# Will this change to a Trainium2 kernel pass its check?

The kernel runs 3 model parts in a row (pythia, phi, minicpm) on the 8 cores of one Trainium2 chip. It is written with Tile and Bass and kept as a source tree under src/, which a build step joins into one file. The check builds it, runs it in the instruction-level simulator with the race detector on, and compares the outputs with a reference. The source before the change passes.

## The change

~~~diff
--- a/src/main.py
+++ b/src/main.py
@@ -22,7 +22,7 @@
     "phi.sum1 minicpm.att0",
     "minicpm.att1 phi.end1 phi.store0",
     "minicpm.att2",
-    "minicpm.values phi.store1 minicpm.mix minicpm.x2",
+    "minicpm.values minicpm.mix minicpm.x2 phi.store1",
     "minicpm.ffn minicpm.output phi.closed",
 )
 def input_shard_spec():
--- a/src/minicpm/attention.py
+++ b/src/minicpm/attention.py
@@ -79,8 +79,8 @@
         out = k.ctxt[:, n, 2 * pair : 2 * pair + 2, :]
         k.mul("v", out, context_bank(k, pair)[:, n], k.rsb[pair][:])
 def att0(k):
+    receive_queries(k, k.wait("queries", k.qe[:].rearrange("p n i m -> p (n i m)")))
     new_latent(k)
-    receive_queries(k, k.wait("queries", k.qe[:].rearrange("p n i m -> p (n i m)")))
     rope_scores(k, 0)
     new_latent_norm(k)
     rot_evacuations(k, 1, "aa")
@@ -101,19 +101,19 @@
         maximum(k, 1, g)
     negated_max(k, 1)
 def att2(k):
-    for groups in ((0, 1), (2, 3)):
+    for groups, engines in (((0, 1), "aa"), ((2, 3), "vv")):
         weight_transposes(k, 0, groups)
-        weight_evacuations(k, 0, groups, "vv")
+        weight_evacuations(k, 0, groups, engines)
+        for s in range(2):
+            context(k, 0, s, groups)
     softmax_sums(k, 0)
     for g in range(4):
         pair_exponentials(k, 1, g)
     new_exponential(k, 1)
-    for groups in ((0, 1), (2, 3)):
-        for s in range(2):
-            context(k, 0, s, groups)
     new_context(k, 0)
     spread_reciprocals(k, 0)
     weight_transposes(k, 1, (0, 1))
+    k.wait("weights")
     weight_evacuations(k, 1, (0, 1), "vv")
     normalize_context(k, 0)
     context(k, 1, 0, (0, 1))
--- a/src/minicpm/cache.py
+++ b/src/minicpm/cache.py
@@ -56,7 +56,7 @@
 def new_latent_norm(k):
     for pair in range(2):
         k.dve.tensor_reduce(k.ssq[:, pair : pair + 1], _new_rows(k, pair)[:, C + ROT :], AX.X, ALU.add)
-    inverse_rms(k, k.rst[:], k.ssq[:], C, EPS)
+    inverse_rms(k, k.rst[:], k.ssq[:], C, EPS, by_exp=True)
     for pair in range(2):
         latent, factor = _new_rows(k, pair)[:, 0:C], k.rst[:, pair : pair + 1]
         k.dve.scalar_tensor_tensor(k.nlat[:, pair, 0:C], latent, factor, k.gcb[:], ALU.mult, ALU.mult)
--- a/src/minicpm/config.py
+++ b/src/minicpm/config.py
@@ -29,7 +29,7 @@
 ROW_SIN = ROW_COS + 32
 ROW_END = ROW_SIN + 32
 WARM = {
-    "queries": 2, "before the mix": 8, "mix": 6,
+    "queries": 3, "weights": 1, "before the mix": 8, "mix": 6,
     "x2": 9, "activation": 4, "hid": 1, "shares": 6,
 }
 SHARDS = shards(
--- a/src/minicpm/loads.py
+++ b/src/minicpm/loads.py
@@ -44,7 +44,7 @@
 def down_ends(k):
     rest = load(k.wdr, (k.wdr[:], k.ins["w_down"][KT_F * P :, :]))
     tiles = k.ins["w_down"][0 : KT_F * P, :].rearrange("(p t) n -> p t n", p=P)
-    return [rest, *one_each(k.wdl, lambda n: tiles[:, KT_F - 1, D // 2 * n : D // 2 * n + D // 2])]
+    return [*w_down(k, [0]), rest, *one_each(k.wdl, lambda n: tiles[:, KT_F - 1, D // 2 * n : D // 2 * n + D // 2])]
 def down_late(k):
-    return w_down(k, range(len(DOWN)))
+    return w_down(k, range(1, len(DOWN)))
 
--- a/src/minicpm/plan.py
+++ b/src/minicpm/plan.py
@@ -94,7 +94,7 @@
 BANKS = {
     "whole": (0, 1, 2, 3, 4, 5, 6, 7),
     "wait": {
-        "queries": 0, "before the mix": 5,
+        "queries": 0, "weights": 0, "before the mix": 5,
         "mix": 2, "x2": 0, "activation": 2,
         "hid": 2, "shares": 0,
     },
~~~

## Review

The diff moves the context calls of pair 0 in att2 before softmax_sums, switches evacuation engines to "aa" for groups 0 and 1, and adds a "weights" wait. Starting from the hunk at src/minicpm/attention.py line 79: which tiles and banks do weight_transposes, weight_evacuations, context and softmax_sums touch?

~~~text
$ cat -n src/minicpm/attention.py | sed -n '1,80p'
1	from src.common.base import ALU, CORES, F32, P
2	from src.common.order import free_of
3	from src.common.pe import GROUPS, turn
4	from src.common.softmax import exponentials, negated_max_of, row_max, total_and_inverse
5	from src.minicpm.cache import (
6	    new_context, new_exponential, new_latent, new_latent_columns, new_latent_norm, new_scores, rot_evacuations,
7	)
8	from src.minicpm.config import B, C, H, HL, ROW, SCALE
9	def receive_queries(k, warm):
10	    regions = [k.whole16("received", n)[:, 0 : HL * B] for n in range(3)]
11	    rope, *lat = [region.rearrange("p (h r i) -> p h r i", h=HL, r=CORES) for region in regions]
12	    flat = lambda out: out.rearrange("p r i -> p (r i)")
13	    pairs = [
14	        (flat(rope[rows, h]), k.qrecv[:, ROW * h + C : ROW * h + ROW]) for rows in GROUPS for h in range(HL)
15	    ]
16	    pairs += [
17	        (flat(lat[n][:, h]), k.qrecv[:, ROW * h + P * n : ROW * h + P * n + P]) for n in range(2) for h in range(HL)
18	    ]
19	    turn(k, pairs, k.ident[0:B, 0:B])
20	    for letter, dst, src in (("a", k.qr[:], rope), ("v", k.qe[:, 0], lat[0]), ("a", k.qe[:, 1], lat[1])):
21	        dst = dst[:, :, 0:H].rearrange("p i (h r) -> p i h r", r=CORES)
22	        inst = k.copy(letter, dst, src.rearrange("p h r i -> p i h r"))
23	        free_of(k.tc, inst, warm, "PE runs it ahead of the transposes copied here")
24	def scores_bank(k, pair, g):
25	    return k.whole("scores", [pair, g])
26	def rope_scores(k, pair):
27	    for s in range(2):
28	        i = 2 * pair + s
29	        for g in ((1, 2, 3, 0), (0, 1, 2, 3))[pair]:
30	            rows = GROUPS[g]
31	            keys = k.rott[rows, 4 * i : 4 * i + 4, :].rearrange("p n s -> p (n s)")
32	            k.mm(scores_bank(k, pair, g)[64 * s : 64 * s + 64, :], k.qr[rows, i, :], keys, start=True)
33	def scores(k, pair, g):
34	    for n in range(2):
35	        for s in range(2):
36	            i = 2 * pair + s
37	            k.mm(scores_bank(k, pair, g)[64 * s : 64 * s + 64, :], k.qe[:, n, i, :], k.kt[i][:, g::4, :, n])
38	def maximum(k, pair, g):
39	    row_max(k, k.mx[pair][:, g : g + 1], scores_bank(k, pair, g))
40	def negated_max(k, pair):
41	    negated_max_of(k, k.nb[pair][:], k.mx[pair][:], k.snew[:, pair : pair + 1], SCALE, k.m4[pair][:])
42	def pair_exponentials(k, pair, g):
43	    src = scores_bank(k, pair, g).rearrange("q (b u p) -> q b p u", b=2, u=2)
44	    exponentials(k, k.pm[:, 2 * g : 2 * g + 2], src, k.nb[pair][:], SCALE, sums=k.sums[pair][:, g : g + 1])
45	def softmax_sums(k, pair):
46	    k.dve.tensor_scalar(k.dg[pair][:], k.idp[:], k.sums[pair][:, 4:5], None, ALU.mult)
47	    total_and_inverse(k, k.total[pair][:], k.rs[pair][:], k.sums[pair][:])
48	def weight_bank(k, pair, groups, s):
49	    return k.whole("weights", [(pair, groups[0]), s])
50	def weight_transposes(k, pair, groups):
51	    for g in groups:
52	        for b in (2 * g, 2 * g + 1):
53	            for s in range(2):
54	                rows, col = slice(64 * s, 64 * s + H), H * (b - 2 * groups[0])
55	                words = k.pm[rows, b].rearrange("q p u -> q (p u)").bitcast(F32)
56	                k.tr(weight_bank(k, pair, groups, s)[:, col : col + H], words, k.identf[rows, rows])
57	def weight_evacuations(k, pair, groups, engines):
58	    first, n = 2 * groups[0], 2 * len(groups)
59	    for s in range(2):
60	        dst = k.ptw[pair][:, s, first : first + n].rearrange("p b m u -> p (b m u)").bitcast(F32)
61	        k.copy(engines[s], dst, weight_bank(k, pair, groups, s)[:, 0 : n * H])
62	def context_bank(k, pair):
63	    return k.whole("context", pair)[:, 0 : 4 * H].rearrange("c (k s m) -> c k s m", k=2, s=2)
64	def context(k, pair, s, groups):
65	    ptw, i, out = k.ptw[pair], 2 * pair + s, context_bank(k, pair)
66	    for g in groups:
67	        for b in (2 * g, 2 * g + 1):
68	            for u in range(2):
69	                t = 4 * (2 * (b % 2) + u) + g
70	                for n in range(2):
71	                    start = (s, b, u, n) == (0, 0, 0, 0)
72	                    k.mm(out[:, n, s, :], k.lat[i][:, t, n::2], ptw[:, s, b, :, u], start=start)
73	def spread_reciprocals(k, pair):
74	    out = k.whole("reciprocals", pair)[:, 0:P]
75	    k.tr(out, k.rs[pair][:].to_broadcast([P, P]), k.identf[:])
76	    k.copy("v", k.rsb[pair][:], out.rearrange("c (s m) -> c s m", s=2)[:, :, 0:H])
77	def normalize_context(k, pair):
78	    for n in range(2):
79	        out = k.ctxt[:, n, 2 * pair : 2 * pair + 2, :]
80	        k.mul("v", out, context_bank(k, pair)[:, n], k.rsb[pair][:])
~~~

Lines 48 to 72 of src/minicpm/attention.py show weight and context tiles taken with k.whole, and a start flag set once per pair. Hazards now named: context of pair 0 sharing a PSUM bank with later weights or live scores, the "weights" warm bank 0, and the "queries" bank. From the BANKS hunk in src/minicpm/plan.py: which bank does each tile take?

~~~text
$ cat -n src/minicpm/plan.py | sed -n '62,141p'
62	    "ncol": held([P, 2, 6], "att0"),
63	    "snew": held([P, 2], "att0 att2", F32),
64	    "qe": held([P, 2, BL, 64], "ready att2"),
65	    "qr": held([P, BL, 64], "ready att2"),
66	    **{f"kt{i}": held([P, ST, P, 2], f"keys att{i // 2}") for i in range(BL)},
67	    "rott": held([P, BL * 4, P], "keys att1"),
68	    "pm": held([P, 8, P, 2], "att1 att2"),
69	    **{f"ptw{i}": held([P, 2, 8, H, 2], "att2") for i in range(2)},
70	    **{f"mx{i}": held([P, 4], "att0 att2", F32) for i in range(2)},
71	    **{f"m4{i}": held([P, 1], "att0 att2", F32) for i in range(2)},
72	    **{f"nb{i}": held([P, 1], "att0 att2", F32) for i in range(2)},
73	    **{f"sums{i}": held([P, 5], "att0 att2", F32) for i in range(2)},
74	    **{f"total{i}": held([P, 1], "att0 att2", F32) for i in range(2)},
75	    **{f"rs{i}": held([P, 1], "att0 att2", F32) for i in range(2)},
76	    **{f"rsb{i}": held([P, 2, H], "att0 att2", F32) for i in range(2)},
77	    **{f"dg{i}": held([P, 2, H], "att0 att2") for i in range(2)},
78	    "ctxt": held([P, 2, BL, H], "att0 values"),
79	    "mixrow": held([P, 640], "values ffn"),
80	    "mixt": held([P, 5, 4, B], "mix"),
81	    "part": held([P, NL], "mix ffn"),
82	    "x2s": held([B, KD, B], "mix ffn"),
83	    "h2t": held([P, KD, B], "ffn"),
84	    "sq2": held([P, KD, B], "ffn"),
85	    "sqs": held([P, B], "ffn"),
86	    "r2": held([P, 1], "ffn", F32),
87	    "gz": held([P, 224], "values ffn", F32),
88	    "hid": held([P, 224], "ffn"),
89	    "hidt": held([P, KT_F, B], "ffn"),
90	    "hidr": held([REM, B], "ffn"),
91	    "psend": held([P, CORES, NB], "ffn"),
92	    "fin": held([P, NB], "ffn"),
93	}
94	BANKS = {
95	    "whole": (0, 1, 2, 3, 4, 5, 6, 7),
96	    "wait": {
97	        "queries": 0, "before the mix": 5,
98	        "mix": 2, "x2": 0, "activation": 2,
99	        "hid": 2, "shares": 0,
100	    },
101	    "rows": 0,
102	    "w_uk": (4, 5),
103	    "x": (4, 5),
104	    "rms": 7,
105	    "new": 3,
106	    "queries": 0,
107	    "absorbed": (6, 1),
108	    "rope": 2,
109	    "keys": (0, 5),
110	    "staging": (((4, 3), (6, 1)), ((7, 2), (4, 3)), ((6, 1), (7, 2)), ((4, 3), (6, 1))),
111	    "position": (7, 4),
112	    "columns": 7,
113	    "received": (2, 6, 0),
114	    "scores": ((0, 1, 2, 3), (4, 5, 6, 7)),
115	    "weights": {(0, 0): (0, 1), (0, 2): (2, 3), (1, 0): (1, 3), (1, 2): (4, 5), (1, 3): (1, 3)},
116	    "context": (0, 2),
117	    "reciprocals": (2, 6),
118	    "heads": (0, 1, 2),
119	    "mix": (7, 0, 1, 3, 4),
120	    "w_o": (2, 6),
121	    "x2": (3, 4),
122	    "gate_up": 5,
123	    "squares": 7,
124	    "hid": (0, 1, 3, 4),
125	    "down": (2, 7, 0),
126	    "out": 6,
127	}
~~~

Lines 96 to 117 place context of pair 0 in bank 0, weights (0, 0) in banks 0 and 1, weights (0, 2) in banks 2 and 3, and weights (1, 0) in banks 1 and 3. The change puts the "weights" warm-up in bank 0 between new_context and normalize_context of pair 0. Where are wait, whole, free_of and the tile lookup defined, and where is wait used?

~~~text
$ grep -rnE 'def (wait|whole|whole16|free_of|warm|_bank|bank|context_bank|turn|inverse_rms|held|w_down|psum)\b|k\.wait\(|BANKS|WARM' src
src/pythia/config.py:26:WARM = {"statistics": 100, "second gains": 16}
src/pythia/layer.py:12:    TILES, BANKS, SHARDS, WARM = plan.TILES, plan.BANKS, config.SHARDS, config.WARM
src/pythia/plan.py:50:BANKS = {
src/common/report.py:7:    plans = {"shared": (constants.TILES, {})} | {layer.NAME: (layer.TILES, layer.BANKS) for layer in LAYERS}
src/common/norm.py:21:def inverse_rms(k, out, squares, width, eps, by_exp=False):
src/common/layer.py:28:        return [self.mm(out, zeros(self, P), moving, start=True) for _ in range(self.WARM[wait])]
src/common/arena.py:22:def held(shape, life, dtype=BF16, bufs=1, follows=None):
src/common/arena.py:68:    def bank(self, owner, purpose, at, shape, dtype):
src/common/arena.py:100:    def bank(self, purpose, shape, dtype=F32, at=None):
src/common/order.py:5:def free_of(tc, inst, others, reason):
src/common/pe.py:10:def turn(k, pairs, ident=None):
src/common/program.py:8:        plans = {"shared": (constants.TILES, {})} | {layer.NAME: (layer.TILES, layer.BANKS) for layer in layers}
src/phi/config.py:30:WARM = {}
src/phi/layer.py:73:    TILES, BANKS, SHARDS, WARM = plan.TILES, plan.BANKS, config.SHARDS, config.WARM
src/phi/plan.py:58:BANKS = {
src/phi/loads.py:19:def w_down(k, which):
src/minicpm/mix.py:59:    k.wait("before the mix")
src/minicpm/mix.py:61:    k.wait("mix")
src/minicpm/mix.py:69:    waiting = k.wait("x2")
src/minicpm/config.py:31:WARM = {
src/minicpm/layer.py:27:    TILES, BANKS, SHARDS, WARM = plan.TILES, plan.BANKS, config.SHARDS, config.WARM
src/minicpm/layer.py:54:    def whole(self, purpose, at=None):
src/minicpm/layer.py:56:    def whole16(self, purpose, at=None):
src/minicpm/layer.py:58:    def wait(self, name, moving=None):
src/minicpm/plan.py:94:BANKS = {
src/minicpm/attention.py:62:def context_bank(k, pair):
src/minicpm/attention.py:83:    receive_queries(k, k.wait("queries", k.qe[:].rearrange("p n i m -> p (n i m)")))
src/minicpm/ffn.py:91:    k.wait("activation")
src/minicpm/ffn.py:93:    k.wait("hid")
src/minicpm/ffn.py:96:    k.wait("shares")
src/minicpm/loads.py:31:def w_down(k, which):
~~~

The grep placed the lookup in src/minicpm/layer.py at lines 54 to 58, the warm-up product in src/common/layer.py at line 28, and the bank method in src/common/arena.py at lines 68 and 100. Starting with src/common/arena.py: is a bank a fresh Tile tile that retires the earlier owner, or one tile per bank shared by views, which would leave a live context in bank 0 exposed?

~~~text
$ cat -n src/common/arena.py | sed -n '18,97p'
18	        n = WIDTH[self.dtype]
19	        for width in self.shape[1:]:
20	            n *= width
21	        return -(-n // ALIGN) * ALIGN * self.bufs
22	def held(shape, life, dtype=BF16, bufs=1, follows=None):
23	    stages = life.split()
24	    return Held(tuple(shape), stages[0], stages[-1], dtype, bufs, follows)
25	def followers(plans):
26	    tiles = ((owner, name, tile) for owner, (tiles, _) in plans.items() for name, tile in tiles.items())
27	    return {(owner, name): tuple(tile.follows.split(".")) for owner, name, tile in tiles if tile.follows}
28	def lives(plans, timeline):
29	    steps = {stage: n for n, stages in enumerate(timeline) for stage in stages.split()}
30	    staged = {stage.split(".")[0] for stage in steps}
31	    out = {}
32	    for owner, (tiles, _) in plans.items():
33	        for name, tile in tiles.items():
34	            ends = (0, len(timeline))
35	            if owner in staged:
36	                ends = steps[f"{owner}.{tile.first}"], steps[f"{owner}.{tile.last}"]
37	            assert ends[0] <= ends[1], f"{owner}.{name} ends before it begins"
38	            out[owner, name] = (tile.bytes, *ends)
39	    return out
40	def every_second(plans):
41	    return [*plans][2::2]
42	class Arena:
43	    def __init__(self, ctx, tc, plans, timeline):
44	        self.plans, self.timeline, self.step, self.keys = plans, timeline, 0, {}
45	        self.lives = lives(plans, timeline)
46	        self.at = pack(self.lives, SBUF_BYTES, followers(plans), every_second(plans))
47	        self.sbuf = ctx.enter_context(tc.sbuf_pool(name="arena", bufs=1))
48	        self.psum = ctx.enter_context(tc.psum_pool(name="banks", bufs=1))
49	    def check(self, owner, name):
50	        _, first, last = self.lives[owner, name]
51	        assert first <= self.step <= last, f"{owner}.{name} is used in '{self.timeline[self.step]}', outside its life"
52	    def check_view(self, view):
53	        self.check(*self.keys[view.tensor.name])
54	    def tile(self, owner, name):
55	        held, label = self.plans[owner][0][name], f"{owner}_{name}"
56	        at = self.at[owner, name]
57	        tile = self.sbuf.tile(list(held.shape), held.dtype, name=label, tag=label, bufs=held.bufs, offset=at)
58	        self.keys[tile[:].tensor.name] = owner, name
59	        return tile
60	    def finish(self):
61	        unused = set(self.lives) - set(self.keys.values())
62	        assert not unused, f"tiles that nothing names: {sorted(unused)}"
63	    def bank_number(self, owner, purpose, at):
64	        n = self.plans[owner][1][purpose]
65	        for key in at if isinstance(at, list) else [] if at is None else [at]:
66	            n = n[key]
67	        return n
68	    def bank(self, owner, purpose, at, shape, dtype):
69	        n = self.bank_number(owner, purpose, at)
70	        return self.psum.tile(shape, dtype, name=f"{owner}_{purpose}_b{n}", offset=n * BANK_BYTES)
71	class Series:
72	    def __init__(self, scope, name, n):
73	        self.scope, self.name, self.n = scope, name, n
74	    def __len__(self):
75	        return self.n
76	    def __getitem__(self, i):
77	        if not 0 <= i < self.n:
78	            raise IndexError(f"{self.name}{i}")
79	        return getattr(self.scope, f"{self.name}{i}")
80	class Scope:
81	    def __init__(self, arena, owner, outer=None):
82	        self._arena, self._owner, self._outer, self._placed = arena, owner, outer, {}
83	    def __getattr__(self, name):
84	        if name.startswith("_"):
85	            raise AttributeError(name)
86	        tiles = self._arena.plans[self._owner][0]
87	        if name in tiles:
88	            self._arena.check(self._owner, name)
89	            if name not in self._placed:
90	                self._placed[name] = self._arena.tile(self._owner, name)
91	            return self._placed[name]
92	        if f"{name}0" in tiles:
93	            return Series(self, name, sum(1 for _ in takewhile(lambda i: f"{name}{i}" in tiles, count())))
94	        if self._outer is None:
95	            raise AttributeError(f"{self._owner} has no {name}")
96	        return getattr(self._outer, name)
97	    def new(self, name):
~~~

The grep named src/minicpm/layer.py lines 54, 56 and 58 for whole, whole16 and wait; the diff's "weights" and "queries" warm-ups call wait. How does wait build its tile?

~~~text
$ cat -n src/minicpm/layer.py | sed -n '20,99p'
20	    k.stream.run("minicpm_first_cache", first_cache(k), row=SHORT)
21	def gate(k):
22	    before_x, to = GATED
23	    k.stream.run("minicpm_gate0", gate_up(k, range(1, before_x)))
24	    k.stream.run("minicpm_gate1", gate_up(k, range(before_x, to)), k.x_there)
25	class MiniCPM(Layer):
26	    NAME = "minicpm"
27	    TILES, BANKS, SHARDS, WARM = plan.TILES, plan.BANKS, config.SHARDS, config.WARM
28	    FLOWS = config.FLOWS
29	    STAGES = {"meet": lambda k: None, "early": early, "fetch": fetch, "hand": hand, "more": second_cache, "gate": gate}
30	    STAGES |= {"ready": ready, "arrived": x_arrived, "start": begin}
31	    STAGES |= {"squares": squares_of_x, "rms": rms_of_x, "project": project, "keys": keys}
32	    STAGES |= {"att0": att0, "att1": att1, "att2": att2, "values": values, "mix": mix, "x2": await_x2, "ffn": ffn}
33	    STAGES |= {"output": output}
34	    def start(self):
35	        self.banks = [self.bank("whole", [P, BANK], at=n) for n in range(8)]
36	        self.banks16 = [b[:].bitcast(BF16) for b in self.banks]
37	    def arrivals(self):
38	        return self.kvrecv, self.qrecv, self.inbox
39	    @property
40	    def x(self):
41	        return self.inbox[0:B, 0:D]
42	    @property
43	    def mrecv(self):
44	        return self.inbox[:, 0:640]
45	    @property
46	    def x2t(self):
47	        return self.inbox[:, 640 : 640 + KD * B].rearrange("p (t b) -> p t b", b=B)
48	    @property
49	    def precv(self):
50	        return self.inbox[:, D:].rearrange("p (s n) -> p s n", s=CORES)
51	    @property
52	    def orow(self):
53	        return self.x
54	    def whole(self, purpose, at=None):
55	        return self.banks[self.bank_number(purpose, at)][:]
56	    def whole16(self, purpose, at=None):
57	        return self.banks16[self.bank_number(purpose, at)]
58	    def wait(self, name, moving=None):
59	        return self.idle(self.whole("wait", name), name, moving)
~~~

src/minicpm/layer.py lines 34 to 59 show eight whole-bank tiles made once in start, with whole returning views of them and wait passing such a view to idle, so neither call allocates a tile that could retire context 0 in bank 0. The grep named src/common/layer.py line 28 for the warm-up product: which columns of the bank does it write, and can it hit the columns 0 to 4*H of the context?

~~~text
$ cat -n src/common/layer.py | sed -n '1,60p'
1	from src.common.arena import Scope
2	from src.common.base import ACT, ALU, F32, P
3	from src.common.constants import zeros
4	from src.common.exchange import Exchange
5	from src.common.pipeline import Handshake
6	from src.common.stream import Stream
7	class Core:
8	    def __init__(self, tc, arena):
9	        self.tc, self.nc, self.arena = tc, tc.nc, arena
10	        self.stream, self.xch, self.hands = Stream(tc), Exchange(tc, arena), Handshake(tc)
11	        self.shared = Scope(arena, "shared")
12	class Layer(Scope):
13	    def __init__(self, core, ins, out):
14	        super().__init__(core.arena, self.NAME, core.shared)
15	        self.tc, self.nc, self.ins, self.out = core.tc, core.nc, ins, out
16	        self.stream, self.xch, self.hands = core.stream, core.xch, core.hands
17	        nc = core.nc
18	        self.pe, self.act, self.dve, self.pool, self.sp = nc.tensor, nc.scalar, nc.vector, nc.gpsimd, nc.sync
19	        self.start()
20	    def start(self):
21	        pass
22	    def mm(self, out, weights, moving, start=False, stop=True):
23	        return self.pe.matmul(out, weights, moving, start=start, stop=stop, skip_group_check=True)
24	    def tr(self, out, in_, ident=None):
25	        return self.pe.transpose(out, in_, self.ident[:] if ident is None else ident)
26	    def idle(self, out, wait, moving=None):
27	        moving = zeros(self, out.shape[-1]) if moving is None else moving
28	        return [self.mm(out, zeros(self, P), moving, start=True) for _ in range(self.WARM[wait])]
29	    def engine(self, letter):
30	        return {"v": self.dve, "a": self.act, "p": self.pool}[letter]
31	    def copy(self, letter, out, in_):
32	        engine = self.engine(letter)
33	        return (engine.copy if letter == "a" else engine.tensor_copy)(out=out, in_=in_)
34	    def copy_words(self, letter, out, in_):
35	        return self.copy(letter, out.bitcast(F32), in_.bitcast(F32))
36	    def add(self, letter, out, in0, in1):
37	        return self.engine(letter).tensor_tensor(out=out, in0=in0, in1=in1, op=ALU.add)
38	    def mul(self, letter, out, in0, in1):
39	        return self.engine(letter).tensor_tensor(out=out, in0=in0, in1=in1, op=ALU.mult)
40	    def affine(self, letter, out, in_, gain, bias=None):
41	        if letter == "a":
42	            if bias is None:
43	                return self.act.mul(out, in_, gain)
44	            return self.act.activation(out=out, in_=in_, func=ACT.Identity, scale=gain, bias=bias)
45	        add = {} if bias is None else {"op1": ALU.add}
46	        return self.engine(letter).tensor_scalar(out=out, in0=in_, scalar1=gain, scalar2=bias, op0=ALU.mult, **add)
47	    def gelu(self, out, in_, bias):
48	        return self.act.activation(out=out, in_=in_, func=ACT.Gelu_apprx_tanh, bias=bias, scale=1.0)
~~~

src/common/layer.py lines 26 to 28 show the warm-up as a start=True product of zeros over the full width of the passed view, which src/minicpm/layer.py line 59 makes the whole bank. So context 0 in bank 0 is written over if it is still unread. From the att2 hunk: does any line before the weight evacuations of pair 1 already read context 0, or is normalize_context the reader that follows?

~~~text
$ cat -n src/minicpm/attention.py | sed -n '81,140p'
81	def att0(k):
82	    new_latent(k)
83	    receive_queries(k, k.wait("queries", k.qe[:].rearrange("p n i m -> p (n i m)")))
84	    rope_scores(k, 0)
85	    new_latent_norm(k)
86	    rot_evacuations(k, 1, "aa")
87	    for g in range(4):
88	        scores(k, 0, g)
89	        maximum(k, 0, g)
90	        if g == 1:
91	            new_latent_columns(k)
92	    new_scores(k)
93	    negated_max(k, 0)
94	def att1(k):
95	    for g in range(4):
96	        pair_exponentials(k, 0, g)
97	    new_exponential(k, 0)
98	    rope_scores(k, 1)
99	    for g in range(4):
100	        scores(k, 1, g)
101	        maximum(k, 1, g)
102	    negated_max(k, 1)
103	def att2(k):
104	    for groups in ((0, 1), (2, 3)):
105	        weight_transposes(k, 0, groups)
106	        weight_evacuations(k, 0, groups, "vv")
107	    softmax_sums(k, 0)
108	    for g in range(4):
109	        pair_exponentials(k, 1, g)
110	    new_exponential(k, 1)
111	    for groups in ((0, 1), (2, 3)):
112	        for s in range(2):
113	            context(k, 0, s, groups)
114	    new_context(k, 0)
115	    spread_reciprocals(k, 0)
116	    weight_transposes(k, 1, (0, 1))
117	    weight_evacuations(k, 1, (0, 1), "vv")
118	    normalize_context(k, 0)
119	    context(k, 1, 0, (0, 1))
120	    weight_transposes(k, 1, (2,))
121	    weight_evacuations(k, 1, (2,), "va")
122	    context(k, 1, 1, (0, 1))
123	    weight_transposes(k, 1, (3,))
124	    weight_evacuations(k, 1, (3,), "va")
125	    softmax_sums(k, 1)
126	    context(k, 1, 0, (2,))
127	    context(k, 1, 1, (2,))
128	    spread_reciprocals(k, 1)
129	    context(k, 1, 0, (3,))
130	    context(k, 1, 1, (3,))
131	    new_context(k, 1)
132	    normalize_context(k, 1)
~~~

Lines 114 to 118 show new_context and spread_reciprocals of pair 0, then weight_transposes and weight_evacuations of pair 1, and that normalize_context of pair 0, its reader in lines 77 to 80, comes after the hunk's k.wait("weights"). Still open: whether new_context reads or only adds to the bank, and what new_latent and by_exp do. The diff names src/minicpm/cache.py: what do new_latent, new_latent_norm and new_context write and read, and with which bank?

~~~text
$ cat -n src/minicpm/cache.py | sed -n '34,106p'
34	        return fill, drain, banks + ([k.kt[i]] if half else [])
35	    whole = [*(k.lat[i] for i in sequences), k.identf]
36	    pipeline.run_halves(k, "early_latents", [step(*half) for half in halves], 3, whole)
37	def new_latent_rows(k):
38	    raw, rope, spread = k.kvrecv, KV - ROT, [B, CORES, KV]
39	    out, squares = k.dexp[:, 0 : CORES * KV].rearrange("q (r j) -> q r j", r=CORES), k.dexp[:, CORES * KV :]
40	    k.mul("p", k.nrow[:], raw[:], k.cm[:])
41	    k.mul("p", k.nturn[:, 0:16], raw[:, rope + 16 : KV], k.sm[:, 0:16])
42	    k.mul("p", k.nturn[:, 16:32], raw[:, rope : rope + 16], k.sm[:, 16:32])
43	    k.add("p", k.nrow[:, rope:], k.nrow[:, rope:], k.nturn[:])
44	    ranks = k.ranks[:].unsqueeze(2).to_broadcast(spread)
45	    k.mul("p", out, k.nrow[:].unsqueeze(1).to_broadcast(spread), ranks)
46	    k.mul("p", k.nsq[:], raw[:], k.lm[:])
47	    k.mul("p", k.nsq[:], k.nsq[:], raw[:])
48	    k.copy("p", squares[:, 0:KV], k.nsq[:])
49	    k.pool.tensor_tensor(out=squares[:, KV:], in0=k.nsq[:], in1=squares[:, 0:KV], op=ALU.subtract)
50	def _new_rows(k, pair):
51	    return k.whole("position", pair)[:, 0 : C + ROT + 2 * KV]
52	def new_latent(k):
53	    for pair in range(2):
54	        sel = k.sel[:, 2 * pair : 2 * pair + 2, :].rearrange("q s m -> q (s m)")
55	        k.mm(_new_rows(k, pair), sel, k.dexp[:], start=True)
56	def new_latent_norm(k):
57	    for pair in range(2):
58	        k.dve.tensor_reduce(k.ssq[:, pair : pair + 1], _new_rows(k, pair)[:, C + ROT :], AX.X, ALU.add)
59	    inverse_rms(k, k.rst[:], k.ssq[:], C, EPS)
60	    for pair in range(2):
61	        latent, factor = _new_rows(k, pair)[:, 0:C], k.rst[:, pair : pair + 1]
62	        k.dve.scalar_tensor_tensor(k.nlat[:, pair, 0:C], latent, factor, k.gcb[:], ALU.mult, ALU.mult)
63	        k.copy("a", k.nlat[:, pair, C:], _new_rows(k, pair)[:, C : C + ROT])
64	def new_latent_columns(k):
65	    columns = k.whole("columns")[:, 384:396]
66	    for pair in range(2):
67	        for n, cols in enumerate((slice(0, C, 2), slice(1, C, 2), slice(C + ROT - P, C + ROT))):
68	            out = columns[:, 6 * pair + 2 * n : 6 * pair + 2 * n + 2]
69	            k.mm(out, k.nlat[:, pair, cols], k.ident[:, 0:P:64], start=pair == 0 and n == 0)
70	    k.copy("a", k.ncol[:].rearrange("p a b -> p (a b)"), columns)
71	def new_scores(k):
72	    out = k.whole("columns")
73	    for s in range(2):
74	        rows = slice(64 * s, 64 * s + 64)
75	        for pair in range(2):
76	            for n in range(2):
77	                col = k.ncol[:, pair, 2 * n + s : 2 * n + s + 1]
78	                k.mm(out[rows, pair : pair + 1], k.qe[:, n, 2 * pair + s, :], col, start=pair == 0 and n == 0)
79	    for s in range(2):
80	        rows = slice(64 * s, 64 * s + 64)
81	        for pair in range(2):
82	            k.mm(out[rows, pair : pair + 1], k.qr[96:P, 2 * pair + s, :], k.ncol[96:P, pair, 4 + s : 5 + s])
83	    k.copy("a", k.snew[:], out[:, 0:2])
84	def new_exponential(k, pair):
85	    exponentials(k, k.sums[pair][:, 4:5], k.snew[:, pair : pair + 1], k.nb[pair][:], SCALE)
86	def new_context(k, pair):
87	    for n in range(2):
88	        out = k.whole("context", pair)[:, 2 * H * n : 2 * H * n + 2 * H]
89	        k.mm(out, k.nlat[:, pair, n:C:2], k.dg[pair][:].rearrange("p s m -> p (s m)"))
~~~

Lines 86 to 89 show that new_context only adds to bank 0 without start, and lines 50 to 55 place new_latent in position banks 7 and 4, apart from received banks 2, 6, 0. Still open: down_ends now also loads chunk 0 of w_down, and phi.store1 moves. From the loads hunk: which tiles does w_down fill?

~~~text
$ cat -n src/minicpm/loads.py | sed -n '1,50p'
1	from src.common.base import D, P
2	from src.common.stream import load, one_each, row
3	from src.minicpm.config import (
4	    C, DOWN, FL, GATE_UP, KT_F, Q, QW, ROW_COS, ROW_GC, ROW_SIN,
5	)
6	def small(k):
7	    rows = [
8	        (k.rows[:, ROW_COS : ROW_COS + 16], k.ins["cos"][:, :]),
9	        (k.rows[:, ROW_SIN : ROW_SIN + 16], k.ins["sin"][:, :]),
10	        (k.rows[:, ROW_GC : ROW_GC + C], row(k.ins["g_c"][:])),
11	    ]
12	    columns = lambda name: k.ins[name][:].rearrange("(p t) -> p t", p=P)
13	    w_uk = load(k.wuk, (k.wuk[:], k.ins["w_uk"].rearrange("(p k) h e -> p k (h e)", p=P)))
14	    w_kv = load(k.wkv, (k.wkv[:], k.ins["w_kv"].rearrange("(p t) n -> p t n", p=P)))
15	    gains = one_each([k.gat, k.gmt], lambda n: columns(("g_a", "g_m")[n]))
16	    return [*gains, load(k.rows, *rows), w_uk, w_kv]
17	def long_rows(k, name, width, a, b, rows=slice(None)):
18	    return k.ins[name][rows, :].rearrange("(p t) n -> p (t n)", p=P)[:, a * width : b * width]
19	def w_q(k):
20	    return Q.loads(k.wq, lambda t, a, b: [(t[:], long_rows(k, "w_q", QW, a, b))])
21	def latents(k, i):
22	    source = k.ins["lat_past"].rearrange("b (p t) c -> b p (t c)", p=P)[i]
23	    return load(k.lat[i], (k.lat[i][:].rearrange("p t c -> p (t c)"), source))
24	def rope_keys(k, pair):
25	    source = k.ins["rot_past"][2 * pair : 2 * pair + 2].rearrange("b (p t) r -> (b p) (t r)", t=32)
26	    return load(k.rot[pair], (k.rot[pair][:].rearrange("p t r -> p (t r)"), source))
27	def gate_up(k, which):
28	    flat = lambda tile, j: tile[:, j].rearrange("p t n -> p (t n)")
29	    pieces = lambda t, a, b: [(flat(t, j), long_rows(k, name, FL, a, b)) for j, name in enumerate(("w_gate", "w_up"))]
30	    return GATE_UP.loads(k.wg, pieces, which)
31	def w_down(k, which):
32	    pieces = lambda t, a, b: [(t[:].rearrange("p t n -> p (t n)"), long_rows(k, "w_down", D, a, b, slice(0, KT_F * P)))]
33	    return DOWN.loads(k.wd, pieces, which)
34	def early_cache(k):
35	    return [latents(k, 1), latents(k, 2)]
36	def first_cache(k):
37	    return [latents(k, 0)]
38	def second_cache(k):
39	    w_uv = load(k.wuv, (k.wuv[:], k.ins["w_uv"].rearrange("(p k) h e -> p k h e", p=P)))
40	    return [w_uv, *w_o(k), latents(k, 3), rope_keys(k, 0), rope_keys(k, 1), *gate_up(k, [0])]
41	def w_o(k):
42	    rows = k.ins["w_o"].rearrange("(j q c) n -> q j (c n)", j=4, c=5)
43	    return [load(k.wo, *((k.wo[:, j].rearrange("p c n -> p (c n)"), rows[:, j]) for j in range(4)))]
44	def down_ends(k):
45	    rest = load(k.wdr, (k.wdr[:], k.ins["w_down"][KT_F * P :, :]))
46	    tiles = k.ins["w_down"][0 : KT_F * P, :].rearrange("(p t) n -> p t n", p=P)
47	    return [rest, *one_each(k.wdl, lambda n: tiles[:, KT_F - 1, D // 2 * n : D // 2 * n + D // 2])]
48	def down_late(k):
49	    return w_down(k, range(len(DOWN)))
~~~

Lines 44 to 49 show that the hunk moves the first DOWN piece from the down_late run into the down_ends run. Lines 49 to 51 of src/common/arena.py refuse a tile used outside its life. Where are down_ends and down_late run, and what stands in the schedule rows?

~~~text
$ grep -rnE 'down_ends|down_late|"wd[lr{]|f"wd|"minicpm\.|phi\.|DOWN = |def (lat|values|x_arrived|store)|by_exp|"(lat|store|wg|wo|wuv|rows|dexp)' src
src/main.py:3:from src.phi.layer import Phi
src/main.py:10:    "pythia.rest phi.fetch",
src/main.py:11:    "phi.hand pythia.down",
src/main.py:12:    "phi.stats0 pythia.second",
src/main.py:13:    "pythia.third phi.turn0 phi.stats1",
src/main.py:14:    "phi.totals pythia.sixth pythia.fifth",
src/main.py:15:    "phi.turn1 phi.qkv0 minicpm.meet",
src/main.py:16:    "phi.qkv1 pythia.end",
src/main.py:17:    "phi.up minicpm.early phi.open phi.up_more",
src/main.py:18:    "minicpm.fetch minicpm.hand pythia.store_last phi.down0",
src/main.py:19:    "minicpm.more minicpm.ready phi.down1 phi.out0 phi.sum0 minicpm.arrived phi.down1_end",
src/main.py:20:    "minicpm.gate minicpm.squares minicpm.start minicpm.rms minicpm.project",
src/main.py:21:    "minicpm.keys phi.end0",
src/main.py:22:    "phi.sum1 minicpm.att0",
src/main.py:23:    "minicpm.att1 phi.end1 phi.store0",
src/main.py:24:    "minicpm.att2",
src/main.py:25:    "minicpm.values phi.store1 minicpm.mix minicpm.x2",
src/main.py:26:    "minicpm.ffn minicpm.output phi.closed",
src/pythia/down.py:80:def store(k, i):
src/pythia/down.py:109:def store_last(k):
src/pythia/norm.py:28:    inverse_deviation(k, k.rstd_of[i][:], k.mv_of[i][:, 1:2], by_exp=True)
src/pythia/config.py:19:DOWN = Chunks.every(2, NF)
src/pythia/layer.py:14:    STAGES |= {"fifth": fifth, "sixth": sixth, "end": end, "store_last": store_last}
src/pythia/plan.py:41:    **{f"wo{j}": held([P, D], "up fifth") for j in range(3)},
src/pythia/plan.py:48:    "work": held([P, OWN], "down end", F32),
src/common/norm.py:12:def inverse_deviation(k, out, variance, by_exp=False):
src/common/norm.py:13:    if by_exp:
src/common/norm.py:21:def inverse_rms(k, out, squares, width, eps, by_exp=False):
src/common/norm.py:24:    if by_exp:
src/common/exchange.py:121:    def store(self, queue, out, here, row=None):
src/common/exchange.py:139:    def store(self, xch, queue, out):
src/phi/down.py:4:from src.phi.attention import owns_rest
src/phi/down.py:5:from src.phi.config import CW, DOWN, JT, MT, OUT
src/phi/norm.py:7:from src.phi.config import SLICES, TT
src/phi/config.py:22:DOWN = Chunks.every(2, JT)
src/phi/layer.py:5:from src.phi.attention import scores, share_rest, softmax, transpose_mix, transpose_p, transpose_qk, values
src/phi/layer.py:6:from src.phi.config import DOWN, DOWN_EARLY, E, NL, QKV, QKV_EARLY, TT, UP, UP_EARLY
src/phi/layer.py:7:from src.phi.down import down_section, send_first
src/phi/layer.py:8:from src.phi.loads import vectors, w_down, w_o, w_qkv, w_up
src/phi/layer.py:9:from src.phi.norm import small_vectors, stats0, stats1, totals, turn0, turn1
(86 lines in all)
~~~

src/main.py lines 19 to 26 give the end of the schedule, with minicpm.att2 alone at line 24; the 86 lines were cut before the minicpm ones, so the place of down_ends was not shown. Narrowed to src/minicpm: in which stages do down_ends and down_late run, and which lives have the wd tiles?

~~~text
$ grep -rnE 'down_ends|down_late|"wd|f"wd|DOWN|wdl|wdr|"inbox|"dexp|"lat|f"lat|def (mix|await_x2|values|keys|ready|begin|project)\b' src/minicpm
src/minicpm/mix.py:5:from src.minicpm.loads import down_ends, down_late
src/minicpm/mix.py:54:def values(k):
src/minicpm/mix.py:57:    k.stream.run("minicpm_down_ends", down_ends(k), load_silu_table(k))
src/minicpm/mix.py:58:def mix(k):
src/minicpm/mix.py:67:def await_x2(k):
src/minicpm/mix.py:70:    k.stream.run("minicpm_down_late", down_late(k), waiting[len(waiting) // 3])
src/minicpm/config.py:26:DOWN = Chunks((0, 1), (1, 2), (2, 3), (3, 5))
src/minicpm/front.py:73:def ready(k):
src/minicpm/front.py:79:def begin(k):
src/minicpm/front.py:81:def project(k):
src/minicpm/front.py:89:def keys(k):
src/minicpm/plan.py:4:    B, BL, C, DOWN, FL, GATE_UP, H, HE, HL, HQ, KT_F, KV, NB, NL, Q, QW, REM, ROT, ROW, ROW_END, ST,
src/minicpm/plan.py:13:    **{f"lat{i}": held([P, ST, C], f"{life} att2", follows=freed) for i, (life, freed) in enumerate(LATENTS)},
src/minicpm/plan.py:21:    **DOWN.tiles("wd", lambda n: [P, n, D], "values ffn"),
src/minicpm/plan.py:22:    **{f"wdl{n}": held([P, D // 2], "values ffn") for n in range(2)},
src/minicpm/plan.py:23:    "wdr": held([REM, D], "values ffn"),
src/minicpm/plan.py:41:    "inbox": held([P, D + CORES * NB], "meet ffn"),
src/minicpm/plan.py:58:    "dexp": held([B, CORES * KV + 2 * KV], "keys att0"),
src/minicpm/ffn.py:6:from src.minicpm.config import B, DOWN, EPS, GATE_UP, KT_F, NB, NL, OUT_ENGINES, REM
src/minicpm/ffn.py:61:    tile_(k.hidr[:], k.wdr[:], parts, start=True)
src/minicpm/ffn.py:63:        tile_(k.hidt[:, t, :], DOWN.of(k.wd, t), parts)
src/minicpm/ffn.py:65:    tile_(last, k.wdl[0][:], parts[:1])
src/minicpm/ffn.py:66:    tile_(last, k.wdl[1][:], parts[1:], first_core=4)
src/minicpm/loads.py:4:    C, DOWN, FL, GATE_UP, KT_F, Q, QW, ROW_COS, ROW_GC, ROW_SIN,
src/minicpm/loads.py:22:    source = k.ins["lat_past"].rearrange("b (p t) c -> b p (t c)", p=P)[i]
src/minicpm/loads.py:33:    return DOWN.loads(k.wd, pieces, which)
src/minicpm/loads.py:44:def down_ends(k):
src/minicpm/loads.py:45:    rest = load(k.wdr, (k.wdr[:], k.ins["w_down"][KT_F * P :, :]))
src/minicpm/loads.py:47:    return [rest, *one_each(k.wdl, lambda n: tiles[:, KT_F - 1, D // 2 * n : D // 2 * n + D // 2])]
src/minicpm/loads.py:48:def down_late(k):
src/minicpm/loads.py:49:    return w_down(k, range(len(DOWN)))
~~~

src/minicpm/plan.py lines 21 to 23 give the wd, wdl and wdr tiles the same life, values to ffn, and src/minicpm/mix.py line 57 runs down_ends in values, so the moved load lies inside its life. Still open: the by_exp hunk in src/minicpm/cache.py. The grep named src/common/norm.py line 24: does the by_exp branch compute the same quantity?

~~~text
$ cat -n src/common/norm.py | sed -n '1,40p'
1	from src.common.base import ACT, ALU, AX
2	def row_stats(k, out, in_):
3	    return k.dve.bn_stats(out=out, in_=in_)
4	def mean_and_variance(k, out, triples):
5	    k.dve.bn_aggr(out=out, in_=triples)
6	def two_pass_stats(k, out, in_, junk, acc):
7	    n = in_.shape[-1]
8	    k.act.activation(out=junk, in_=in_, func=ACT.Identity, accum_out=acc[:, 0:1])
9	    k.act.mul(acc[:, 1:2], acc[:, 0:1], -1.0 / n)
10	    k.act.mul(out[:, 1:2], acc[:, 0:1], 1.0 / n)
11	    k.act.activation(out=junk, in_=in_, func=ACT.Square, bias=acc[:, 1:2], accum_out=out[:, 2:3])
12	def inverse_deviation(k, out, variance, by_exp=False):
13	    if by_exp:
14	        k.act.activation(out=out, in_=variance, func=ACT.Ln, bias=k.eps[:])
15	        k.act.activation(out=out, in_=out, func=ACT.Exp, scale=-0.5)
16	    else:
17	        k.act.activation(out=out, in_=variance, func=ACT.Sqrt, bias=k.eps[:], scale=1.0)
18	        k.dve.reciprocal(out=out, in_=out)
19	def normalize_rows(k, out, in_, mean, factor):
20	    return k.dve.tensor_scalar(out=out, in0=in_, scalar1=mean, scalar2=factor, op0=ALU.subtract, op1=ALU.mult)
21	def inverse_rms(k, out, squares, width, eps, by_exp=False):
22	    n, cols = out.shape[0], out.shape[-1]
23	    k.dve.tensor_scalar(out, squares, 1.0 / width, eps, ALU.mult, ALU.add)
24	    if by_exp:
25	        k.act.activation(out=out, in_=out, func=ACT.Ln)
26	        k.act.activation(out=out, in_=out, func=ACT.Exp, scale=-0.5)
27	    else:
28	        k.pool.tensor_tensor(out, out, k.mhalf[0:n, 0:cols], ALU.pow)
29	def sum_over(k, out, in_):
30	    with k.nc.allow_low_precision("sum of squares, averaged over the model width"):
31	        k.dve.tensor_reduce(out, in_, AX.X, ALU.add)
~~~

src/common/norm.py lines 23 to 28: by_exp computes exp(-0.5 ln m) where the other branch raises m to a tile named mhalf, on a mean square plus EPS; the value of mhalf and other users of it were not read. Does the zeroing of context 0 in bank 0 decide the outcome as wrong values?

## Verdict

1. The change moves the context products of pair 0 earlier and adds a warm-up named "weights", one product, in bank 0 (src/minicpm/plan.py hunk).
2. Context of pair 0 also lies in bank 0 (plan.py line 116). src/minicpm/layer.py lines 34 to 35 and 54 to 59 make each bank one tile of minicpm, of which whole returns views, so the warm-up in bank 0 writes the very tile that holds context 0.
3. The warm-up is a start=True product with zeros over the whole bank (src/common/layer.py lines 26 to 28). It falls after new_context, which only adds to the bank (cache.py lines 86 to 89), and before normalize_context, which reads context 0 (attention.py lines 77 to 80). Before the change nothing wrote bank 0 between those two.
4. Likely Tile orders the write after the sums and the read after the write, through the same tile, so no race or cycle: the reader gets zeros, and ctxt of pair 0 becomes zero, finite and wrong.
5. Earlier context: weights (0, 0) take banks 0 and 1 and are evacuated first; weights (0, 2) take 2 and 3; the start flag stays on the first product.
6. new_latent in banks 7 and 4 is apart from received banks 2, 6, 0. wd tiles live from values to ffn, as wdl do.
7. Open, weighed as minor: the reorder of phi.store1, the load queue, the ordering dropped by free_of, and mhalf.

Forecast: wrong values.

## The check

~~~text
tile_stack_pythia_phi_minicpm_b.py: 48 modules, 2701 lines
Relative error of output 0 in the simulator: 4.075e-03
Relative error of output 1 in the simulator: 5.973e-03
Relative error of output 2 in the simulator: 1.088e-01
E   AssertionError: relative error 1.088059e-01 > 2e-2 in output 2
E   assert 0.10880594449825479 < 0.02
1 failed
~~~

## Finding the cause

Output 2 fails at 1.088e-01 against 2e-2, outputs 0 and 1 report 4.075e-03 and 5.973e-03, and no race or stale read is reported. Lines 103 to 132 of attention.py and 113 to 117 of plan.py give the banks held around the new warm-up. Does the error fall below 2e-2 when the "weights" product goes to bank 4?

The changed att2 calls k.wait("weights") after new_context, spread_reciprocals and weight_transposes of pair 1, but before normalize_context of pair 0. The BANKS hunk maps "weights" to bank 0, where context of pair 0 lies (src/minicpm/plan.py line 116). idle in src/common/layer.py lines 26 to 28 writes zeros with start=True over the whole bank, so normalize_context reads zeros and ctxt of pair 0 is lost. At that point bank 2 holds the reciprocals and banks 1 and 3 hold weights (1, 0). Bank 4 held scores of pair 1, group 0, which pair_exponentials has read earlier in program order, and it is next written by the transposes of weights (1, 2).

~~~diff
--- a/src/minicpm/plan.py
+++ b/src/minicpm/plan.py
@@ -94,7 +94,7 @@
 BANKS = {
     "whole": (0, 1, 2, 3, 4, 5, 6, 7),
     "wait": {
-        "queries": 0, "weights": 0, "before the mix": 5,
+        "queries": 0, "weights": 4, "before the mix": 5,
         "mix": 2, "x2": 0, "activation": 2,
         "hid": 2, "shares": 0,
     },
~~~

The kernel likely passes: context of pair 0 survives in bank 0 until normalize_context reads it, the warm-up product stays in place on bank 4, and the error of output 2 likely falls to the order of the other two outputs, below 2e-2.

~~~text
tile_stack_pythia_phi_minicpm_b.py: 48 modules, 2701 lines
Relative error of output 0 in the simulator: 4.075e-03
Relative error of output 1 in the simulator: 5.973e-03
Relative error of output 2 in the simulator: 7.516e-03
1 passed
~~~

## Why

In att2 the change adds k.wait("weights") between new_context and normalize_context of pair 0, and src/minicpm/plan.py maps that wait to bank 0, where context of pair 0 also lies. The idle function in src/common/layer.py writes a product with zeros over the whole bank with start=True, so normalize_context reads what that product left instead of the context. The changed kernel failed on output 2, at 1.088e-01. With "weights" moved to bank 4 as the one edit, it passed, at 7.516e-03; this isolates the bank choice.

In these runs a warm-up product in a bank whose context was still to be read failed, whereas the kernel passed with no such product between new_context and normalize_context, and with it in bank 4, whose scores pair_exponentials reads earlier in att2.

Read before the verdict: src/minicpm/attention.py:1-80, src/minicpm/plan.py:62-141, src/common/arena.py:18-97, src/minicpm/layer.py:20-99, src/common/layer.py:1-60, src/minicpm/attention.py:81-140, src/minicpm/cache.py:34-106, src/minicpm/loads.py:1-50, src/common/norm.py:1-40.
